# Will this change to a Trainium2 kernel pass its check?

The kernel runs 3 model parts in a row (ditl, santa, persimmon) on the 8 cores of one Trainium2 chip. It is written with Tile and Bass and kept as a source tree under src/, which a build step joins into one file. The check builds it, runs it in the instruction-level simulator with the race detector on, and compares the outputs with a reference. The source before the change passes.

## The change

~~~diff
--- a/src/common/exchange.py
+++ b/src/common/exchange.py
@@ -1,4 +1,7 @@
-from src.common.types import ADD
+from contextlib import contextmanager
+from concourse import mybir
+from concourse.replica_groups import get_cc_xor_peer_info
+from src.common.types import CORES
 class Due:
     total = {}
 def _land(cc, slot, inc, wait, acquire, sources=()):
@@ -12,7 +15,16 @@
 def scatter(cc, slot, dst, src, pattern, wait=True, acquire=None, **sizes):
     inc = cc.remote_dma_broadcast_einops(dst, src, remote_sem=cc.sems[slot], rearrange=pattern, sizes=sizes or None)
     _land(cc, slot, inc, wait, dst if acquire is None else acquire)
-def reduce(cc, slot, dst, src, pattern, **sizes):
-    inc = cc.remote_dma_broadcast_einops(dst, src, remote_sem=cc.sems[slot], reduce=pattern, op=ADD, sizes=sizes or None)
-    _land(cc, slot, inc, True, dst, [src])
+def to_core_0(env, cc, slot, dst, src, whole):
+    for arm in env.tc.SwitchCoreId([mybir.EngineType.Pool], n=128):
+        rank = arm.logical % CORES
+        peers = [get_cc_xor_peer_info(arm.logical - rank + r, r, node_id_4=arm.node_id_4) for r in range(CORES)]
+        to = peers[rank]
+        cc.remote_dma(dst[rank], src, remote_sem=cc.sems[slot], pid=to.peer_pid, routing_id=to.peer_routing_id, dma_engine_mask=to.peer_dma_mask)
+        if rank == 0:
+            cc.wait_inc(cc.sems[slot], sum(p.peer_dma_mask.bit_count() for p in peers), acquire=[whole])
+@contextmanager
+def on_core_0(env):
+    with env.tc.If(env.pid == 0):
+        yield
 
--- a/src/ditl/layer.py
+++ b/src/ditl/layer.py
@@ -80,8 +80,11 @@
     ffn.down(env, m)
 def finish(env, cc, slot):
     m = env.ditl
-    exchange.gather(cc, slot, env.y0_all[:, :, :], m.y[:], "R p f -> S R p f")
+    exchange.to_core_0(env, cc, slot, [env.y0_all[r] for r in range(8)], m.y[:], env.y0_all[:, :, :])
 def store(env, parts):
-    for p, n, rows in (tokens.all_rows(env.outs[0])[i] for i in parts):
-        env.nc.sync.dma_start(out=rows.rearrange("i r f -> r i f"), in_=env.y0_all[:, p : p + n, :])
+    if not parts:
+        return
+    with exchange.on_core_0(env):
+        for p, n, rows in (tokens.all_rows(env.outs[0])[i] for i in parts):
+            env.nc.sync.dma_start(out=rows.rearrange("i r f -> r i f"), in_=env.y0_all[:, p : p + n, :])
 
--- a/src/persimmon/layer.py
+++ b/src/persimmon/layer.py
@@ -36,7 +36,8 @@
 def output(env, cc, slot):
     m = env.persimmon
     out.run(env, m)
-    exchange.gather(cc, slot, m.ys[:], m.y[:], "R p f -> S p R f")
+    exchange.to_core_0(env, cc, slot, [m.ys[:, r, :] for r in range(8)], m.y[:], m.ys[:])
 def finish(env):
-    env.nc.sync.dma_start(out=env.outs[2][:, :], in_=env.persimmon.ys[:].rearrange("p r f -> p (r f)"))
+    with exchange.on_core_0(env):
+        env.nc.sync.dma_start(out=env.outs[2][:, :], in_=env.persimmon.ys[:].rearrange("p r f -> p (r f)"))
 
--- a/src/santa/layer.py
+++ b/src/santa/layer.py
@@ -54,12 +54,16 @@
     part = ffn.down(env, m, g, nb)
     exchange.scatter(cc, slot, getattr(m, f"z{nb}")[:], part[:], "R (S i) t f -> S (R i) t f", i=16)
 def add_up(env, cc, slot, g, nb, which):
-    m = env.santa
+    m, dst = env.santa, env.y1[g][nb]
     y = ffn.add_up(env, m, g, nb, which, env.persimmon.work if g else None)
-    exchange.gather(cc, slot, env.y1[g][nb], y, "R p f -> S R p f")
+    if g:
+        exchange.gather(cc, slot, dst, y, "R p f -> S R p f")
+    else:
+        exchange.to_core_0(env, cc, slot, [dst[r] for r in range(8)], y, dst)
 def store(env, g, nb):
     cols = slice(nb * 512, (nb + 1) * 512)
-    env.nc.sync.dma_start(out=env.outs[1][384 * g : 384 * g + 384, cols].rearrange("(r i) f -> r i f", i=48), in_=env.y1[g][nb])
+    with exchange.on_core_0(env):
+        env.nc.sync.dma_start(out=env.outs[1][384 * g : 384 * g + 384, cols].rearrange("(r i) f -> r i f", i=48), in_=env.y1[g][nb])
 def block_1(env):
     tc, m, stream = env.tc, env.santa, env.stream
     stream.hold()
~~~

## Review

No result has been printed yet; the change replaces a gather with per-core remote sends to core 0 and puts stores under a condition. How do _land, gather and scatter count increments and place their waits in src/common/exchange.py?

~~~text
$ cat -n src/common/exchange.py | sed -n '1,17p'
1	from src.common.types import ADD
2	class Due:
3	    total = {}
4	def _land(cc, slot, inc, wait, acquire, sources=()):
5	    key = (id(cc), slot)
6	    Due.total[key] = Due.total.get(key, 0) + inc
7	    if wait:
8	        cc.wait_inc(cc.sems[slot], Due.total.pop(key), acquire=[acquire], acquire_for_writing=list(sources))
9	def gather(cc, slot, dst, src, pattern, wait=True, acquire=None):
10	    inc = cc.remote_dma_broadcast_einops(dst, src, remote_sem=cc.sems[slot], repeat=pattern)
11	    _land(cc, slot, inc, wait, dst if acquire is None else acquire)
12	def scatter(cc, slot, dst, src, pattern, wait=True, acquire=None, **sizes):
13	    inc = cc.remote_dma_broadcast_einops(dst, src, remote_sem=cc.sems[slot], rearrange=pattern, sizes=sizes or None)
14	    _land(cc, slot, inc, wait, dst if acquire is None else acquire)
15	def reduce(cc, slot, dst, src, pattern, **sizes):
16	    inc = cc.remote_dma_broadcast_einops(dst, src, remote_sem=cc.sems[slot], reduce=pattern, op=ADD, sizes=sizes or None)
17	    _land(cc, slot, inc, True, dst, [src])
~~~

src/common/exchange.py lines 4 to 8 keep pending counts per cc and slot in Due.total, and each wait names an acquire region. Hazards: source reuse without a wait, unreached or mixed counts, condition or arm rules, and stores reading early. Where in lib/concourse are SwitchCoreId, the collective, remote_dma and get_cc_xor_peer_info defined?

~~~text
$ grep -rnE 'SwitchCoreId|def remote_dma|def get_cc_xor_peer_info|def collective|def wait_inc|def If\b|def partition_id|get_cc_xor' lib/concourse
(library or docs, not printed)
~~~

The tile.py grep pointed to lines 663, 727 and 756, which describe collectives with SwitchCoreId arms and wait_inc. How does wait_inc count and acquire?

~~~text
$ cat -n lib/concourse/tile.py | sed -n '710,789p'
(library or docs, not printed)
~~~

The same grep, cut at 40 lines, did not show a definition of remote_dma in tile.py. Where is remote_dma defined, and which lines name its source or local semaphore?

~~~text
$ grep -rnE 'remote_dma\(|acquire_for_writing|local_sem|def .*remote_dma' lib/concourse/tile.py
(library or docs, not printed)
~~~

The grep in lib pointed to lib/concourse/replica_groups.py line 551 for get_cc_xor_peer_info. What does it return for a logical id and a relative index?

~~~text
$ cat -n lib/concourse/replica_groups.py | sed -n '500,579p'
(library or docs, not printed)
~~~

replica_groups.py lines 551 to 565 show that core id base plus r xor r gives the base core, so each peers entry likely routes core r to core 0 with its own mask. The tile.py grep pointed to line 1108 for remote_dma: how does it release the source?

~~~text
$ cat -n lib/concourse/tile.py | sed -n '1100,1145p'
(library or docs, not printed)
~~~

tile.py lines 1118 to 1139 show that a send without local_sem gets a tracked completion semaphore, so the source reuse likely keeps a wait. Who else reads or writes y0_all, y1 and ys, and where are they and manual order placed?

~~~text
$ grep -rnE 'y0_all|\.y1\b|\bys\b|manual_schedule|tile_critical|y1 =|"y"|env\.pid|nc\.sync\.|gpsimd|priority|queue' src
src/ditl/layer.py:10:    for i, (p, n, rows) in enumerate(tokens.own_rows(env.ins["ditl_x"], env.pid)):
src/ditl/layer.py:17:        pack.load(env.nc.gpsimd, name, env.ins["ditl_" + name])
src/ditl/layer.py:83:    exchange.gather(cc, slot, env.y0_all[:, :, :], m.y[:], "R p f -> S R p f")
src/ditl/layer.py:86:        env.nc.sync.dma_start(out=rows.rearrange("i r f -> r i f"), in_=env.y0_all[:, p : p + n, :])
src/ditl/plan.py:18:    "y": ([128, 1024], BF16, A + 10 * KB),
src/ditl/mod.py:9:        env.nc.sync.dma_start(out=m.bgate[:, g, :], in_=env.ins["ditl_b_mod"][first : first + 1024].unsqueeze(0))
src/ditl/qkv.py:5:    bias.load(env.nc.gpsimd, m.brow, [env.ins[name][:] for name in ("ditl_b_v", "ditl_b_o", "ditl_b_down")])
src/main.py:20:        stack.enter_context(tc.manual_schedule(engines={engines.PE, engines.DVE, engines.Pool, engines.SP}))
src/main.py:21:        env.pid = nc.partition_id([engines.SP, engines.Activation])
src/common/norm.py:10:    nc.gpsimd.wait_ge(s.dve.sem, n)
src/common/norm.py:12:    n = s.pool.up(nc.gpsimd.tensor_tensor(out=r, in0=w[:, at + 2 : at + 3], in1=minus_half[rows], op=POW))
src/common/section.py:21:    with env.tc.tile_critical(name=name, done=done):
src/common/stream.py:17:        with self.env.tc.tile_critical(name="pause", done={(self.paused, 1): []}):
src/common/stream.py:18:            self.env.nc.sync.wait_ge(self.gate, self.held)
src/common/stream.py:19:            self.env.nc.sync.nop().then_inc(self.paused, 1)
src/common/stream.py:27:        with self.env.tc.tile_critical(name=f"load_{name}", done=done):
src/common/stream.py:30:                self.env.nc.sync.wait_ge(self.gate, self.held)
src/common/stream.py:32:                self.env.nc.sync.dma_start(out=view, in_=src).then_inc(sem, 16)
src/common/consts.py:24:    pick, eq = nc.gpsimd.affine_select, mybir.AluOpType.is_equal
src/common/consts.py:25:    nc.gpsimd.memset(c.ones32[:], 1.0)
src/common/consts.py:27:    nc.gpsimd.memset(c.ones[:], 1.0)
src/common/consts.py:29:    nc.gpsimd.memset(c.minus_half[:], -0.5)
src/common/consts.py:33:    pick, eq, ge = nc.gpsimd.affine_select, mybir.AluOpType.is_equal, mybir.AluOpType.is_ge
src/common/consts.py:38:        nc.gpsimd.memset(mask[:], 0.0)
src/common/consts.py:40:    nc.gpsimd.memset(c.fold[:], 0.0)
src/common/env.py:8:        self.y0_all = self.nc.dram_tensor("y0_all", [8, 128, 1024], BF16)
src/common/env.py:9:        self.y1 = [self.nc.dram_tensor(f"y1_{g}", [4, 8, 48, 512], BF16) for g in range(2)]
src/santa/layer.py:43:    with tc.collective(replica_groups=ALL, shared_outs=[env.y0_all[:, :, :], m.h2s1[:]], sems=2) as cc:
src/santa/layer.py:59:    exchange.gather(cc, slot, env.y1[g][nb], y, "R p f -> S R p f")
src/santa/layer.py:62:    env.nc.sync.dma_start(out=env.outs[1][384 * g : 384 * g + 384, cols].rearrange("(r i) f -> r i f", i=48), in_=env.y1[g][nb])
src/santa/layer.py:67:    landing = [m.h2s0[:], m.z0[:], m.z1[:], m.z2[:], m.z3[:], env.y1[1][0:2]]
src/santa/layer.py:86:    with tc.collective(replica_groups=ALL, shared_outs=[c.hs[:], env.y1[1][2:4], m.z0[:], m.z1[:]], sems=5) as cc:
src/santa/layer.py:113:    with tc.collective(replica_groups=ALL, shared_outs=[c.mixes[:], c.ys[:], m.z2[:], m.z3[:], env.y1[0][:, :, :, :]], sems=8) as cc:
src/santa/fold.py:8:        nc.sync.dma_start(out=m.ga[:, i], in_=env.ins[name][:].rearrange("(h p k) -> p h k", p=128, k=8))
src/santa/ffn.py:19:                nc.gpsimd.wait_ge(s.pe.sem, s.pe.n)
src/persimmon/layer.py:18:    ln.run(env, env.persimmon, (m.y0, m.y1, m.y2, m.y3))
src/persimmon/layer.py:39:    exchange.gather(cc, slot, m.ys[:], m.y[:], "R p f -> S p R f")
src/persimmon/layer.py:41:    env.nc.sync.dma_start(out=env.outs[2][:, :], in_=env.persimmon.ys[:].rearrange("p r f -> p (r f)"))
src/persimmon/plan.py:20:    "ys": ([48, 8, 256], BF16, A),
src/persimmon/plan.py:25:    "y": ([48, 256], BF16, T + 2560),
(52 lines in all)
~~~

src/common/env.py lines 8 and 9 place y0_all and y1 in DRAM; the lines printed show no reader of them other than the stores, but the listing stops short of its 52 lines. Also, src/persimmon/plan.py line 20 places ys at A. src/main.py line 21 takes partition_id on SP and Activation, and line 20 fixes manual order for PE, DVE, Pool and SP. Which lines in the docs describe If, SwitchCoreId, manual order and remote_dma rules?

~~~text
$ grep -rnE 'SwitchCoreId|tc\.If|manual_schedule|remote_dma\b|switch_core_id' docs
(library or docs, not printed)
~~~

The docs grep pointed to 02-tile.md lines 102, 176 and 184. Which lines in lib/concourse show the stub of remote_dma and SwitchCoreId?

~~~text
$ grep -rnE 'def remote_dma\b|def SwitchCoreId|def switch_core_id|def manual_schedule|dma_mask\.bit_count|def get_dma_mask_from_physical|def partition_id|def __eq__|manual_schedule.*(If|Switch)|def in_control_flow' lib/concourse
(library or docs, not printed)
~~~

In src/santa/layer.py, add_up sends the y that ffn.add_up returns. Which tiles hold the y that is sent, and what writes them again in src/santa/ffn.py?

~~~text
$ cat -n src/santa/ffn.py | sed -n '1,61p'
1	from src.common.groups import Groups
2	from src.common.section import section
3	from src.common.types import ACT, ADD
4	from src.santa import config as cfg
5	def up(env, m, g, part, bias, hold_pool=False):
6	    nc, a, h2s, hid = env.nc, env.arena, (m.h2s0, m.h2s1)[g], (m.hid0, m.hid1)[g]
7	    ws = [env.stream.get(f"b_up{j}") for j in range(4)]
8	    with section(env, f"b_up{g}{part}", part % 2) as s:
9	        groups = Groups(env, s, (4, 5))
10	        for n in (2 * part, 2 * part + 1):
11	            def matmuls(bank):
12	                for k in range(cfg.KT):
13	                    last = nc.tensor.matmul(bank[:, 0:384], ws[k // 4][:, k % 4, n * 128 : (n + 1) * 128], h2s[:, :, k, :], start=k == 0, stop=k == cfg.KT - 1)
14	                return last
15	            out = hid[:, n, :].rearrange("p (t s i) -> p s t i", t=3, s=8)
16	            gelu = lambda bank: [nc.scalar.activation(out, bank[:, 0:384].rearrange("p (s t i) -> p s t i", s=8, t=3), ACT.Gelu_apprx_tanh, bias=m.cols[:, bias + n : bias + n + 1])]
17	            groups.run(matmuls, (nc.scalar, s.act, gelu))
18	            if hold_pool and n == 0:
19	                nc.gpsimd.wait_ge(s.pe.sem, s.pe.n)
20	                env.stream.go(nc.tensor)
21	            s.free(s.pe, a.psum[4 + n % 2])
22	            s.free(s.act, a.psum[4 + n % 2])
23	        if g == 0 and part == 3:
24	            nc.scalar.preload_act_table(ACT.Exp)
25	        env.stream.go(nc.tensor)
26	        s.free(s.pe, h2s, *ws)
27	        s.free(s.act, hid, m.cols)
28	def down(env, m, g, nb):
29	    nc, a, hid = env.nc, env.arena, (m.hid0, m.hid1)[g]
30	    part = (m.part0, m.part1, m.part2, m.part0)[nb] if g else (m.part0, m.part1)[nb % 2]
31	    ws = [env.stream.get(f"b_down{j}") for j in range(4)]
32	    with section(env, f"b_down{g}{nb}", nb % 2) as s:
33	        groups = Groups(env, s, (6, 7) if nb % 2 == 0 else (7, 6))
34	        for t in range(3):
35	            def matmuls(bank):
36	                for k in range(cfg.HID):
37	                    last = nc.tensor.matmul(bank, hid[:, k, t * 128 : (t + 1) * 128], ws[k // 2][:, k % 2, nb * 512 : (nb + 1) * 512], start=k == 0, stop=k == cfg.HID - 1)
38	                return last
39	            groups.run(matmuls, (nc.scalar, s.act, lambda bank: [nc.scalar.copy(part[:, t, :], bank)]))
40	            s.free(s.pe, a.psum[groups.banks[t % 2]])
41	            s.free(s.act, a.psum[groups.banks[t % 2]])
42	        env.stream.go(nc.tensor)
43	        s.free(s.pe, hid, *ws)
44	        s.free(s.act, part)
45	    return part
46	def add_up(env, m, g, nb, which, stats=None):
47	    nc, a, fold, rows = env.nc, env.arena, env.consts.fold, slice(64 * g, 64 * g + 48)
48	    z, ps, cols = getattr(m, f"z{nb}"), env.arena.bank(4 + nb % 2), slice(nb * 512, (nb + 1) * 512)
49	    y = getattr(m, f"y{nb}")
50	    with section(env, f"b_sum{g}{nb}", which) as s:
51	        for t in range(3):
52	            last = nc.tensor.matmul(ps[rows], fold[:, t, :], z[:, t, :], start=t == 0, stop=t == 2)
53	        nc.vector.wait_ge(s.pe.sem, s.pe.up(last))
54	        n = s.dve.up(nc.vector.tensor_tensor(out=y[rows], in0=ps[rows], in1=m.x1[rows, cols], op=ADD))
55	        if stats is not None:
56	            nc.vector.wait_ge(s.dve.sem, n)
57	            s.dve.up(nc.vector.bn_stats(out=stats[rows, 6 * nb : 6 * nb + 6], in_=y[rows]))
58	            s.free(s.dve, stats)
59	        s.free(s.pe, z, fold, *a.banks(4 + nb % 2))
60	        s.free(s.dve, y, m.x1, *a.banks(4 + nb % 2))
61	    return y[rows]
~~~

src/santa/ffn.py line 49 gives each nb its own y tile, shared by both groups, and lines 47 and 54 let each group write its own 48 rows of it, so the other group's add_up does not rewrite the rows that were sent. The grep pointed to tile.py line 2623: what does SwitchCoreId demand of joins?

~~~text
$ cat -n lib/concourse/tile.py | sed -n '2623,2702p'
(library or docs, not printed)
~~~

tile.py lines 2643 to 2654 show that the join raises each lane and collective slot to its maximum over the arms. The docs grep pointed to 02-tile.md line 184 on manual order, which src/main.py line 20 uses for SP and Pool. What does it say about control flow inside the region?

~~~text
$ cat -n docs/trainium-docs/programming-models/02-tile.md | sed -n '149,215p'
(library or docs, not printed)
~~~

By 02-tile.md line 204, an If or a Switch written in such a region is not moved, for the engines that the region orders. Closed by lines that were read are the send target, the arms' differing totals and the source release by Tile; the peer masks, the condition's register on other engines and skipped outputs stay open. Does the changed kernel pass?

## Verdict

1. Three gathers (ditl y0_all, santa y1 of group 0, persimmon ys) become one send per core to core 0; all final stores run under pid == 0.
2. Before, exchange.py line 8 announced the arrivals on every core. Now, for these three, only the arms of rank 0 in to_core_0 call wait_inc; tile.py lines 756 to 759 and 2645 to 2647 allow differing totals and raise slots to the maximum at the join.
3. Target and count: replica_groups.py lines 560 to 565 give base + r xor r, which is the base core, so peers[r] describes core r to core 0. Summing all eight masks counts each sender, if each engine adds one; the mask values were not printed, so this is likely but open.
4. Source reuse: for a send that names no local_sem, as here, tile.py lines 1121 to 1123 let Tile assign the completion semaphore that releases the source; ffn.py lines 47 and 49 give each nb its own y tile and each group its own rows of it.
5. Destinations: the printed uses of y0_all and y1 are landings and stores; the stores are now under pid == 0, while y1 of group 1 is still gathered on every core; the grep for them was cut at 40 of 52 lines.
6. Order: inside a manual_schedule region, 02-tile.md line 204 keeps If and Switch in place, and stream.py waits on SP stay in the same order. That If accepts a pid held on SP and Activation is open.
7. The heaviest risk is open: cores 1 to 7 leave outputs unwritten, and no line showed whether the check reads them. Likely it reads core 0, so the kernel passes.

Forecast: passes.

## The check

~~~text
tile_stack_ditl_santa_persimmon.py: 50 modules, 1731 lines
Relative error of output 0 in the simulator: 2.339e-03
Relative error of output 1 in the simulator: 4.617e-03
Relative error of output 2 in the simulator: 4.890e-03
1 passed
~~~

## What the pass rests on

The check passed with relative errors of 2.339e-03, 4.617e-03 and 4.890e-03, though those lines did not show which cores' outputs were compared. By the docstring of wait_inc (defined at tile.py line 727), acquire may name buffers that the peers wrote, and what this core does later with those buffers, reading or writing, is among what waits for the arrivals. Does the body after line 783 limit which buffers acquire may name?

~~~text
$ cat -n lib/concourse/tile.py | sed -n '783,835p'
(library or docs, not printed)
~~~

The relative errors at the pass show that all three outputs were right where the check looked. Which lines of src now call to_core_0 or on_core_0, and with which buffer as whole?

~~~text
$ grep -rnE 'to_core_0|on_core_0|acquire=\[whole\]|shared_outs' src
src/ditl/layer.py:25:    with tc.collective(replica_groups=ALL, shared_outs=landing, sems=6) as cc:
src/ditl/layer.py:83:    exchange.to_core_0(env, cc, slot, [env.y0_all[r] for r in range(8)], m.y[:], env.y0_all[:, :, :])
src/ditl/layer.py:87:    with exchange.on_core_0(env):
src/common/exchange.py:18:def to_core_0(env, cc, slot, dst, src, whole):
src/common/exchange.py:25:            cc.wait_inc(cc.sems[slot], sum(p.peer_dma_mask.bit_count() for p in peers), acquire=[whole])
src/common/exchange.py:27:def on_core_0(env):
src/santa/layer.py:22:    with tc.collective(replica_groups=ALL, shared_outs=[m.xs0[:], m.xs1[:], m.kvs[:], m.mixes[:]], sems=4) as cc:
src/santa/layer.py:43:    with tc.collective(replica_groups=ALL, shared_outs=[env.y0_all[:, :, :], m.h2s1[:]], sems=2) as cc:
src/santa/layer.py:62:        exchange.to_core_0(env, cc, slot, [dst[r] for r in range(8)], y, dst)
src/santa/layer.py:65:    with exchange.on_core_0(env):
src/santa/layer.py:72:    with tc.collective(replica_groups=ALL, shared_outs=landing, sems=7) as cc:
src/santa/layer.py:90:    with tc.collective(replica_groups=ALL, shared_outs=[c.hs[:], env.y1[1][2:4], m.z0[:], m.z1[:]], sems=5) as cc:
src/santa/layer.py:117:    with tc.collective(replica_groups=ALL, shared_outs=[c.mixes[:], c.ys[:], m.z2[:], m.z3[:], env.y1[0][:, :, :, :]], sems=8) as cc:
src/persimmon/layer.py:39:    exchange.to_core_0(env, cc, slot, [m.ys[:, r, :] for r in range(8)], m.y[:], m.ys[:])
src/persimmon/layer.py:41:    with exchange.on_core_0(env):
~~~

The body at tile.py lines 797 to 806 passes acquire on unchanged and restricts no buffer by shared_outs, and the grep shows the line with whole as line 25 of src/common/exchange.py. With the count kept, does core 0 still read its landings in order when that line names the source in place of the destination?

Line 25 of src/common/exchange.py announces the arrivals of all eight senders on core 0 and names whole, so the conditional stores on SP wait for them before they read y0_all, y1_0 or ys. The patch names the source instead: the count stays exact, but the landing buffers have no announced arrival. No collective follows the last block of block_0, so its stores of y1_0 and ys can likely read while peers still write, with the first stores perhaps covered through other waits.

~~~diff
--- a/src/common/exchange.py
+++ b/src/common/exchange.py
@@ -22,7 +22,7 @@
         to = peers[rank]
         cc.remote_dma(dst[rank], src, remote_sem=cc.sems[slot], pid=to.peer_pid, routing_id=to.peer_routing_id, dma_engine_mask=to.peer_dma_mask)
         if rank == 0:
-            cc.wait_inc(cc.sems[slot], sum(p.peer_dma_mask.bit_count() for p in peers), acquire=[whole])
+            cc.wait_inc(cc.sems[slot], sum(p.peer_dma_mask.bit_count() for p in peers), acquire=[src])
 @contextmanager
 def on_core_0(env):
     with env.tc.If(env.pid == 0):
~~~

The build likely goes through, and the run likely fails on core 0 (worker 1) with a RaceCondition between a peer's send and a final store on SP, likely of y1_0; a read of uninitialized ys is less likely.

~~~text
tile_stack_ditl_santa_persimmon.py: 50 modules, 1731 lines
E   concourse.bass_interp.WorkerFailure: Worker process crashed during simulation: 1 (exit code 1)
E   Worker 1 raised bass_rust.NonfiniteError: y1_0 has 196608 nan elements, 100%
E   caused by RuntimeError: in instruction I-4622: OpDebugInfo(OpDebugInfoData { op_name: None, tensorizer_id: None, filename: Some("tile_stack_ditl_santa_persimmon.py"), lineno: Some(1628), bass_funcname: Some("santa_layer__store"), kernel_name: Some("test_tile_stack_ditl_santa_persimmon:timed_kernel"), 
1 failed
~~~

## Why

In src/common/exchange.py, line 25, core 0's `wait_inc` counts the sends of all eight cores and names the landing buffer in `acquire`. By its docstring in lib/concourse/tile.py, the core's later reads and writes of buffers that peers wrote and `acquire` names wait for the arrivals. The changed kernel passed with that line. With the same count but `acquire=[src]`, core 0 (worker 1) failed in `santa_layer__store`: `y1_0` was reported with 196608 NaN elements, 100%. The patch altered the line shared by `y0_all`, `y1_0` and `ys`; the failure bears out the named landing for `y1_0` and does not isolate the other two.

The forecast for the patch named a RaceCondition as likely; the run raised NonfiniteError.

To carry away: the final stores of `y1_0` held where the announced arrivals named the buffer they read, before the change and in the version that passed, and one failed where the same count named the source instead.

Read before the verdict: src/common/exchange.py:1-17, lib/concourse/tile.py:710-789, lib/concourse/replica_groups.py:500-579, lib/concourse/tile.py:1100-1145, src/santa/ffn.py:1-61, lib/concourse/tile.py:2623-2702, docs/trainium-docs/programming-models/02-tile.md:149-215.
